# Will this change to a Trainium2 kernel pass its check?

The kernel runs 3 model parts in a row (unet, rnnt, qwen05) on the 8 cores of one Trainium2 chip. It is written with Tile and Bass and kept as a source tree under src/, which a build step joins into one file. The check builds it, runs it in the instruction-level simulator with the race detector on, and compares the outputs with a reference. The source before the change passes.

## The change

~~~diff
--- a/src/common/exchange.py
+++ b/src/common/exchange.py
@@ -1,12 +1,14 @@
+from src.common.order import behind
 from src.common.shapes import CORES
 ALL = [list(range(CORES))]
-def gather(k, dst, src, pattern, stream="main", **sizes):
-    _send(k, dst, src, stream, sizes, repeat=pattern)
+def gather(k, dst, src, pattern, stream="main", after=None, **sizes):
+    _send(k, dst, src, stream, sizes, after, repeat=pattern)
 def scatter(k, dst, src, pattern, stream="main", **sizes):
-    _send(k, dst, src, stream, sizes, rearrange=pattern)
-def _send(k, dst, src, stream, sizes, **word):
+    _send(k, dst, src, stream, sizes, None, rearrange=pattern)
+def _send(k, dst, src, stream, sizes, after, **word):
     with k.tc.collective(replica_groups=ALL, shared_outs=[dst], sems=1, stream=stream) as cc:
         (recv,) = cc.sems
         inc = cc.remote_dma_broadcast_einops(dst, src, remote_sem=recv, sizes=sizes or None, **word)
+        behind(k, cc.last_trigger.ins, after)
         cc.wait_inc(recv, inc, acquire=[dst])
 
--- a/src/common/output.py
+++ b/src/common/output.py
@@ -1,5 +1,4 @@
 from src.common.exchange import gather
-from src.common.order import queued
 from src.common.shapes import BF16, CORES, P, RUN
 class Rows:
     def __init__(self, k, n, part, own, ch):
@@ -11,12 +10,11 @@
         for t in range(tiles):
             k.nc.tensor.transpose(ps[:, t, :], y[:, t, :], k.consts.ident[:])
         k.nc.vector.tensor_copy(self.rows[:], ps[:].rearrange("p t c -> p (t c)"))
-    def send(self):
+    def send(self, after=None):
         self.every = self.k.nc.dram_tensor(self.name, [self.own // RUN, CORES, RUN, self.ch], BF16)
-        gather(self.k, self.every[:, :, :, :], self.rows[:], "R (i s) c -> S i R s c", stream="rows", s=RUN)
-    def store(self, engine, after=None):
+        gather(self.k, self.every[:, :, :, :], self.rows[:], "R (i s) c -> S i R s c", stream="rows", after=after, s=RUN)
+    def store(self, engine):
         first = self.own * CORES * int(self.part or 0)
         out = self.k.outs[self.n][first : first + self.own * CORES, :].rearrange("(i r s) c -> i r s c", r=CORES, s=RUN)
-        dma = engine.dma_start(out=out, in_=self.every[:, :, :, :])
-        queued(self.k, dma.ins, after)
+        engine.dma_start(out=out, in_=self.every[:, :, :, :])
 
--- a/src/qwen/attention.py
+++ b/src/qwen/attention.py
@@ -18,14 +18,14 @@
         self.mix, self.p, self.tot, self.pt = k.sb(f"q_mix{h}", [P, PER, OWN], BF16), {}, {}, {}
     def scores(self, i, g):
         k, nc, h, part = self.k, self.k.nc, self.h, slice(g * D, g * D + D)
-        w, ps = h * EACH + i, k.ps("qs_ps", [ROWS, WINDOWS, CORES, RUN], bank=4 + g)
+        w, ps = h * EACH + i, k.ps("qs_ps", [ROWS, WINDOWS, CORES, RUN], bank=4 - 2 * i + g)
         heads = self.q[part, i].rearrange("p m s -> p (m s)")
         for b in range(h + 1):
             n = EACH if b < h else i + 1
             nc.tensor.matmul(ps[:, b * EACH : b * EACH + n], lhsT=heads, rhs=self.keys[b][part, :n], start=b == 0, stop=False, skip_group_check=True)
         nc.tensor.matmul(ps[:, w], lhsT=self.spread, rhs=self.mask, start=False, stop=True, skip_group_check=True)
-        self.p[i, g] = k.sb(f"qp{g}", [ROWS, WINDOWS * P], BF16)
-        self.tot[i, g] = exponents(k, "qw", ps[:, : w + 1].rearrange("q i r s -> q (i r s)"), self.p[i, g][:, : (w + 1) * P], g)
+        self.p[i, g] = k.sb(f"qp{h}{i}{g}", [ROWS, WINDOWS * P], BF16)
+        self.tot[i, g] = exponents(k, "qw", ps[:, : w + 1].rearrange("q i r s -> q (i r s)"), self.p[i, g][:, : (w + 1) * P], f"{i}{g}")
     def turned(self, i, g):
         k = self.k
         k.nc.vector.reciprocal(out=self.tot[i, g][:], in_=self.tot[i, g][:])
@@ -46,11 +46,14 @@
         for i in range(EACH):
             for g in range(GROUPS):
                 self.scores(i, g)
-            yield
+        yield
+        for i in range(EACH):
             for g in range(GROUPS):
                 self.turned(i, g)
+            if i:
+                self.mixed(i - 1)
             yield
-            self.mixed(i)
+        self.mixed(EACH - 1)
         yield
 def add_attention(k, l, h, x, mix, name):
     nc, out = k.nc, k.sb(name, [P, TILES, OWN], F32)
--- a/src/qwen/feed.py
+++ b/src/qwen/feed.py
@@ -3,11 +3,11 @@
 from src.common.norm import over_rows, over_tiles
 from src.common.shapes import ACT, ALU, BF16, CORES, F32, P
 from src.qwen.config import OWN, TILES, TOKENS, UNIT_TILES
-from src.qwen.project import row_factor
+from src.qwen.project import row_factor, squares_summed
 def spread_rows(k, l, h, x, vec):
     nc, xg, out = k.nc, k.sb(f"q_xg{h}", [P, TILES, OWN], F32), k.sb(f"q_h{h}", [P, TILES, OWN], BF16)
     nc.gpsimd.tensor_tensor(out=xg[:], in0=x[:], in1=over_rows(vec["g_m", l], OWN), op=ALU.mult)
-    factor = row_factor(k, h, x, bank=5)
+    factor = row_factor(k, h, squares_summed(k, h, x, bank=5))
     nc.vector.tensor_tensor(out=out[:], in0=xg[:], in1=over_tiles(factor[:], TILES), op=ALU.mult)
     every = k.sb(f"h_all{h}", [P, CORES, TILES * OWN], BF16)
     gather(k, every[:], out[:].rearrange("p t n -> p (t n)"), "R p f -> S p R f", stream=f"rows_of_{h}")
@@ -26,7 +26,7 @@
         nc.vector.tensor_tensor(out=hid[:size, m, :], in0=gate[:size], in1=flat[:, 1], op=ALU.mult)
         if m == 0:
             k.stream.window(f"units{l}{h}", mm)
-        yield
+        yield mm
 def shares(k, l, h, hid):
     nc, w = k.nc, k.stream[f"qwen_down{l}"]
     part = k.sb(f"part{h}", [P, CORES, TILES * OWN], BF16)
--- a/src/qwen/layer.py
+++ b/src/qwen/layer.py
@@ -7,7 +7,7 @@
 from src.qwen.rows import first_rows, result
 class Qwen:
     def __init__(self, k, pid):
-        self.k, self.x, self.queries, self.every, self.sent, self.parts = k, [None] * HALVES, {}, {}, {}, {}
+        self.k, self.x, self.queries, self.every, self.sent, self.parts, self.first = k, [None] * HALVES, {}, {}, {}, {}, {}
         self.tables = load.Tables(k, pid)
         self.keys, self.values = ([[None] * HALVES for _ in range(LAYERS)] for _ in range(2))
     def prepare(self):
@@ -16,7 +16,9 @@
     def begin(self, h, y1):
         self.x[h] = first_rows(self.k, h, y1)
     def project(self, l, h):
-        self.queries[h], self.every[h] = project_half(self.k, l, h, self.x[h], self.vec, self.tables)
+        if l:
+            self.settle(h)
+        self.queries[h], self.every[h] = yield from project_half(self.k, l, h, self.x[h], self.vec, self.tables)
     def attend(self, l, h):
         k, q, every = self.k, self.queries[h], self.every[h]
         self.keys[l][h], self.values[l][h], first = every, *value_tiles(k, h, every)
@@ -27,9 +29,14 @@
         yield
         self.sent[h] = spread_rows(k, l, h, self.x[h], self.vec)
         yield
+    def side(self, l, h):
+        yield from self.project(l, h)
+        yield from self.attend(l, h)
     def feed(self, l, h):
         hid = self.k.sb(f"hid{h}", [P, len(UNIT_TILES), TOKENS], BF16)
-        yield from units(self.k, l, h, self.sent[h], hid)
+        for mm in units(self.k, l, h, self.sent[h], hid):
+            self.first.setdefault(f"units{l}{h}", mm)
+            yield
         self.parts[h] = yield from shares(self.k, l, h, hid)
     def settle(self, h):
         self.x[h] = add_shares(self.k, h, self.x[h], self.parts[h], f"q_xa{h}")
--- a/src/qwen/plan.py
+++ b/src/qwen/plan.py
@@ -6,11 +6,13 @@
     ITEMS += [(f"{name}{h}", size) for name, size in (
         ("q_xa", 896), ("q_xb", 896), ("q_xg", 896), ("q_sq", 448), ("q_v", 128), ("q_y", 128), ("q_t", 128), ("q_h", 448),
         ("kv_t", 256), ("kv_b", 128), ("k_cos", 128), ("k_sin", 128), ("kv_send", 128), ("kv_all", 1024), ("v_keys", 512),
-        ("q_q", 448), ("q_mix", 448), ("q_pair", 256), ("h_all", 3584), ("hid", 2560), ("qp", 1024), ("qpt", 896), ("qw_max", 32), ("qw_sum", 32), ("gate", 1024), ("rows1", 1280))]
+        ("q_q", 448), ("q_mix", 448), ("q_pair", 256), ("h_all", 3584), ("hid", 2560), ("qp", 1024), ("qpt", 896), ("qw_max0", 32), ("qw_sum0", 32), ("qw_max1", 32), ("qw_sum1", 32), ("gate", 1024), ("rows1", 1280))]
 ITEMS += [("q_f", 896), ("q_b", 448), ("q_cos", 896), ("q_sin", 896)]
 PLAN = lay(*SHARED, [(f"{name}{h}", 3584) for h in range(2) for name in ("part", "parts")]) | lay(*REST, ITEMS)
 for h in range(2):
     PLAN[f"q_out{h}"] = PLAN[f"q_h{h}"]
     PLAN[f"rows2{h}"] = PLAN[f"h_all{h}"]
     PLAN[f"v_flat{h}"] = PLAN[f"q_xg{h}"]
+    for g in range(2):
+        PLAN[f"qp{h}0{g}"], PLAN[f"qp{h}1{g}"] = PLAN[f"qp{g}"], PLAN[f"hid{h}"] + 1024 * g
 
--- a/src/qwen/project.py
+++ b/src/qwen/project.py
@@ -3,13 +3,14 @@
 from src.common.norm import column_sums, over_rows, over_tiles, rsqrt
 from src.common.shapes import ACT, ALU, BF16, CORES, D, F32, P
 from src.qwen.config import CH, EACH, EPS, OWN, PER, RUN, TILES
-def row_factor(k, h, x, bank):
-    nc, sq = k.nc, k.sb(f"q_sq{h}", [P, TILES, OWN], BF16)
-    nc.scalar.activation(out=sq[:], in_=x[:], func=ACT.Square)
-    tot = column_sums(k, "rms_ps", sq, bank)
+def squares_summed(k, h, x, bank):
+    sq = k.sb(f"q_sq{h}", [P, TILES, OWN], BF16)
+    k.nc.scalar.activation(out=sq[:], in_=x[:], func=ACT.Square)
+    return column_sums(k, "rms_ps", sq, bank)
+def row_factor(k, h, tot):
     v, y, t = (k.sb(f"{n}{h}", [P, OWN], F32) for n in ("q_v", "q_y", "q_t"))
-    nc.vector.tensor_scalar(out=v[:], in0=tot[:], scalar1=1.0 / CH, scalar2=EPS, op0=ALU.mult, op1=ALU.add)
-    rsqrt(nc, y[:], v[:], t[:])
+    k.nc.vector.tensor_scalar(out=v[:], in0=tot[:], scalar1=1.0 / CH, scalar2=EPS, op0=ALU.mult, op1=ALU.add)
+    rsqrt(k.nc, y[:], v[:], t[:])
     return y
 def rotate(k, names, x, trig, rot, ps, out, like):
     nc, n = k.nc, x.shape[1]
@@ -18,15 +19,12 @@
     nc.gpsimd.tensor_tensor(out=a[:], in0=x, in1=over_tiles(trig[:, 0], n), op=ALU.mult)
     nc.vector.tensor_tensor(out=b[:], in0=ps, in1=over_tiles(trig[:, 1], n), op=ALU.mult)
     nc.vector.tensor_tensor(out=out, in0=like(a[:]), in1=like(b[:]), op=ALU.add)
-def keys_values(k, l, h, xg, factor, vec, trig, rot):
+def keys_values(k, l, h, ps, factor, vec, trig, rot):
     nc = k.nc
-    ps = k.ps("kv_ps", [P, 2, OWN], bank=5)
-    for n, name in enumerate("kv"):
-        project(nc, ps[:, n, :], k.stream[f"qwen_{name}{l}"], 0, xg)
     t, b, send = k.sb(f"kv_t{h}", [P, 2, OWN], F32), k.sb(f"kv_b{h}", [P, 1, OWN], BF16), k.sb(f"kv_send{h}", [P, 2, OWN], BF16)
     nc.vector.tensor_tensor(out=t[:], in0=ps[:], in1=over_tiles(factor[:], 2), op=ALU.mult)
     nc.vector.tensor_scalar(out=b[:, 0, :], in0=t[:, 0, :], scalar1=vec["b_k", l], scalar2=None, op0=ALU.add)
-    nc.vector.tensor_scalar(out=send[:, 1, :], in0=t[:, 1, :], scalar1=vec["b_v", l], scalar2=None, op0=ALU.add)
+    nc.scalar.activation(out=send[:, 1, :], in_=t[:, 1, :], func=ACT.Identity, bias=vec["b_v", l], scale=1.0)
     rot_ps = k.ps("krot_ps", [P, 1, OWN], bank=6)
     rotate(k, (f"k_cos{h}", f"k_sin{h}"), b[:], trig[:, 0:2], rot, rot_ps[:], send[:, 0:1, :], lambda v: v)
     every = k.sb(f"kv_all{h}", [P, CORES, 2 * OWN], BF16)
@@ -38,12 +36,9 @@
         n = tiles.stop - tiles.start
         k.nc.vector.tensor_tensor(out=f[out, odd : 7 : 2, :], in0=ps[src, tiles, :], in1=over_tiles(factor[src, :], n), op=ALU.mult)
     return f
-def queries(k, l, h, xg, factor, vec, trig, rot):
-    nc, ps = k.nc, k.ps("q_ps", [P, TILES, OWN], bank=7)
-    for m in range(TILES):
-        project(nc, ps[:, m, :], k.stream[f"qwen_q{l}"], m, xg)
+def queries(k, l, h, ps, factor, vec, trig, rot):
     f, b, q = pair_heads(k, ps, factor), k.sb("q_b", [P, PER, OWN], BF16), k.sb(f"q_q{h}", [P, EACH, PER, RUN], BF16)
-    nc.vector.tensor_tensor(out=b[:], in0=f[:], in1=over_rows(vec["b_q", l], OWN), op=ALU.add)
+    k.nc.vector.tensor_tensor(out=b[:], in0=f[:], in1=over_rows(vec["b_q", l], OWN), op=ALU.add)
     rot_ps = k.ps("qrot_ps", [P, PER, OWN], bank=6)
     rotate(k, ("q_cos", "q_sin"), b[:], trig[:, 2:4], rot, rot_ps[:], q[:].rearrange("p i m s -> p m i s"),
            lambda v: v.rearrange("p m (i s) -> p m i s", i=EACH))
@@ -51,8 +46,18 @@
 def project_half(k, l, h, x, vec, tables):
     xg = k.sb(f"q_xg{h}", [P, TILES, OWN], BF16)
     k.nc.vector.tensor_tensor(out=xg[:], in0=x[:], in1=over_rows(vec["g_a", l], OWN), op=ALU.mult)
-    factor = row_factor(k, h, x, bank=7)
+    kv_ps, q_ps = k.ps("kv_ps", [P, 2, OWN], bank=5), k.ps("q_ps", [P, TILES, OWN], bank=7)
+    for n, name in enumerate("kv"):
+        project(k.nc, kv_ps[:, n, :], k.stream[f"qwen_{name}{l}"], 0, xg)
+    tot = squares_summed(k, h, x, bank=6)
+    for m in range(TILES):
+        project(k.nc, q_ps[:, m, :], k.stream[f"qwen_q{l}"], m, xg)
+    factor = row_factor(k, h, tot)
+    yield
     trig = tables.trig[:, :, h * OWN : (h + 1) * OWN]
-    every = keys_values(k, l, h, xg, factor, vec, trig, tables.rot)
-    return queries(k, l, h, xg, factor, vec, trig, tables.rot), every
+    every = keys_values(k, l, h, kv_ps, factor, vec, trig, tables.rot)
+    yield
+    q = queries(k, l, h, q_ps, factor, vec, trig, tables.rot)
+    yield
+    return q, every
 
--- a/src/schedule.py
+++ b/src/schedule.py
@@ -10,6 +10,7 @@
 from src.unet.load import loads as unet_loads
 from src.windows import WINDOWS
 A, B = 0, 1
+WOVEN = "sm sm sm smm sm sm sm sm s"
 def run(k):
     pid = k.nc.partition_id()
     k.stream = Stream(k, unet_loads(k.ins) + rnnt_loads(k.ins) + qwen_loads(k.ins), WINDOWS)
@@ -28,29 +29,22 @@
         rows0.send()
         through(rnnt.finish(A))
         qwen.begin(A, rnnt.y1[A])
-        qwen.project(0, A)
+        through(qwen.project(0, A))
         rnnt.steps(2, 4)
         weave(qwen.attend(0, A), rnnt.finish(B), "ms ms ms ms mmm")
         qwen.begin(B, rnnt.y1[B])
-        qwen.project(0, B)
         rows0.store(k.nc.sync)
-        weave(qwen.feed(0, A), qwen.attend(0, B), "mmm s m s m s m s m s")
+        weave(qwen.feed(0, A), qwen.side(0, B), WOVEN)
         for rows in rnnt.rows:
-            rows.send()
-        qwen.settle(A)
-        qwen.project(1, A)
-        weave(qwen.feed(0, B), qwen.attend(1, A), "mm s m s m s m s m s m s")
+            rows.send(after=qwen.first["units00"])
+        weave(qwen.feed(0, B), qwen.side(1, A), WOVEN)
         for rows in rnnt.rows:
             rows.store(k.nc.sync)
-        qwen.settle(B)
-        qwen.project(1, B)
-        weave(qwen.feed(1, A), qwen.attend(1, B), "mmm s m s m s m s m s")
+        weave(qwen.feed(1, A), qwen.side(1, B), WOVEN)
         qwen.settle(A)
         ends = [qwen.result(A)]
-        chain = qwen.feed(1, B)
-        next(chain)
-        ends[0].send()
-        through(chain)
+        through(qwen.feed(1, B))
+        ends[0].send(after=qwen.first["units11"])
         ends[0].store(k.nc.sync)
         qwen.settle(B)
         ends.append(qwen.result(B))
~~~

## Review

The diff maps qp{h}1{g} onto hid{h} plus 1024*g in src/qwen/plan.py and moves score banks to 4 - 2*i + g in src/qwen/attention.py. The attention code decides how long each score tile and each bank stays in use. Which instructions write and read p, tot, pt and the banks, and in what order do they come?

~~~text
$ cat -n src/qwen/attention.py | sed -n '1,70p'
1	from src.common.matmul import accumulate, project
2	from src.common.shapes import ALU, BF16, CORES, D, F32, P
3	from src.common.softmax import divided, exponents, turn
4	from src.qwen.config import EACH, GROUPS, OWN, PER, ROWS, RUN, TILES, WINDOWS
5	def value_tiles(k, h, every):
6	    nc, ps = k.nc, k.ps("vt_ps", [P, EACH, P], bank=6, dtype=BF16)
7	    flat, out = k.sb(f"v_flat{h}", [P, EACH, CORES, RUN], BF16), k.sb(f"v_keys{h}", [P, EACH, P], BF16)
8	    first = nc.gpsimd.tensor_copy(flat[:], every[:, :, 1, :].rearrange("p r (i s) -> p i r s", i=EACH))
9	    for i in range(EACH):
10	        nc.tensor.transpose(ps[:, i, :], flat[:, i].rearrange("p r s -> p (r s)"), k.consts.ident[:])
11	    nc.vector.tensor_copy(out[:], ps[:])
12	    return out, first
13	class Attention:
14	    def __init__(self, k, h, q, keys, values, tables):
15	        self.k, self.h, self.q, self.values = k, h, q, values
16	        self.keys = [every[:, :, 0, :].rearrange("p r (i s) -> p i r s", s=RUN) for every in keys]
17	        self.spread, self.mask = tables.spread[:].rearrange("s m t -> s (m t)"), tables.mask[:].rearrange("s (r t) -> s r t", r=CORES)
18	        self.mix, self.p, self.tot, self.pt = k.sb(f"q_mix{h}", [P, PER, OWN], BF16), {}, {}, {}
19	    def scores(self, i, g):
20	        k, nc, h, part = self.k, self.k.nc, self.h, slice(g * D, g * D + D)
21	        w, ps = h * EACH + i, k.ps("qs_ps", [ROWS, WINDOWS, CORES, RUN], bank=4 + g)
22	        heads = self.q[part, i].rearrange("p m s -> p (m s)")
23	        for b in range(h + 1):
24	            n = EACH if b < h else i + 1
25	            nc.tensor.matmul(ps[:, b * EACH : b * EACH + n], lhsT=heads, rhs=self.keys[b][part, :n], start=b == 0, stop=False, skip_group_check=True)
26	        nc.tensor.matmul(ps[:, w], lhsT=self.spread, rhs=self.mask, start=False, stop=True, skip_group_check=True)
27	        self.p[i, g] = k.sb(f"qp{g}", [ROWS, WINDOWS * P], BF16)
28	        self.tot[i, g] = exponents(k, "qw", ps[:, : w + 1].rearrange("q i r s -> q (i r s)"), self.p[i, g][:, : (w + 1) * P], g)
29	    def turned(self, i, g):
30	        k = self.k
31	        k.nc.vector.reciprocal(out=self.tot[i, g][:], in_=self.tot[i, g][:])
32	        self.pt[i, g] = k.sb(f"qpt{g}", [P, WINDOWS, ROWS], BF16)
33	        turn(k, self.p.pop((i, g)), self.h * EACH + i + 1, k.ps("qpt_ps", [P, WINDOWS, ROWS], bank=6, dtype=BF16), self.pt[i, g],
34	             k.nc.vector.tensor_copy if g else k.nc.scalar.copy)
35	    def mixed(self, i):
36	        k, w = self.k, self.h * EACH + i
37	        ps, pair = k.ps("qmix_ps", [ROWS, GROUPS, D], bank=7), k.sb(f"q_pair{self.h}", [ROWS, GROUPS, D], BF16)
38	        for g in range(GROUPS):
39	            accumulate(k.nc, ps[:, g, :], ((self.pt[i, g][:, j, :], self.values[j // EACH][:, j % EACH, g * D : g * D + D]) for j in range(w + 1)))
40	        for g in range(GROUPS):
41	            divided(k, pair[:, g, :], ps[:, g, :], self.tot[i, g][:])
42	        back = k.ps("qback_ps", [P, ROWS], bank=7, dtype=BF16)
43	        k.nc.tensor.transpose(back[:], pair[:].rearrange("q g d -> q (g d)"), k.consts.ident[:ROWS, :ROWS])
44	        self.last = k.nc.scalar.copy(self.mix[:, :, i * RUN : (i + 1) * RUN], back[:].rearrange("p (m s) -> p m s", m=PER))
45	    def run(self):
46	        for i in range(EACH):
47	            for g in range(GROUPS):
48	                self.scores(i, g)
49	            yield
50	            for g in range(GROUPS):
51	                self.turned(i, g)
52	            yield
53	            self.mixed(i)
54	        yield
55	def add_attention(k, l, h, x, mix, name):
56	    nc, out = k.nc, k.sb(name, [P, TILES, OWN], F32)
57	    ps = k.ps("qo_ps", [P, TILES, OWN], bank=4)
58	    for m in range(TILES):
59	        project(nc, ps[:, m, :], k.stream[f"qwen_o{l}"], m, mix)
60	    nc.vector.tensor_tensor(out=out[:], in0=ps[:], in1=x[:], op=ALU.add)
61	    return out
~~~

Lines 29-54 show turned(1, g) taking k.sb("qpt{g}") again; in the changed run() this precedes mixed(0), which reads pt[0, g] at line 39. Lines 19-28 take banks and qp tiles per call. Hazards named: pt[0, g] overwritten or released early, qp on hid bytes, shared banks, send order. Where are sb and ps defined and what do they do with a repeated name?

~~~text
$ grep -rnE 'def sb|def ps|def lay|PLAN|qpt|release|class |arena|alloc' src
src/qwen/layer.py:8:class Qwen:
src/qwen/plan.py:1:from src.common.arena import ACTS, lay
src/qwen/plan.py:9:        ("q_q", 448), ("q_mix", 448), ("q_pair", 256), ("h_all", 3584), ("hid", 2560), ("qp", 1024), ("qpt", 896), ("qw_max", 32), ("qw_sum", 32), ("gate", 1024), ("rows1", 1280))]
src/qwen/plan.py:11:PLAN = lay(*SHARED, [(f"{name}{h}", 3584) for h in range(2) for name in ("part", "parts")]) | lay(*REST, ITEMS)
src/qwen/plan.py:13:    PLAN[f"q_out{h}"] = PLAN[f"q_h{h}"]
src/qwen/plan.py:14:    PLAN[f"rows2{h}"] = PLAN[f"h_all{h}"]
src/qwen/plan.py:15:    PLAN[f"v_flat{h}"] = PLAN[f"q_xg{h}"]
src/qwen/attention.py:13:class Attention:
src/qwen/attention.py:32:        self.pt[i, g] = k.sb(f"qpt{g}", [P, WINDOWS, ROWS], BF16)
src/qwen/attention.py:33:        turn(k, self.p.pop((i, g)), self.h * EACH + i + 1, k.ps("qpt_ps", [P, WINDOWS, ROWS], bank=6, dtype=BF16), self.pt[i, g],
src/qwen/load.py:54:class Tables:
src/main.py:1:from src.common.arena import Arena
src/main.py:9:PLAN = consts.PLAN | unet_plan.PLAN | rnnt_plan.PLAN | qwen_plan.PLAN
src/main.py:17:    with tc.sbuf_pool(name="arena", bufs=1) as sbuf, tc.psum_pool(name="banks", bufs=1) as psum:
src/main.py:18:        run(Kernel(tc, ins, outs, Arena(sbuf, psum, PLAN)))
src/common/section.py:4:    return [{e: k.tc.alloc_semaphore(f"lane{n}_{e}") for e in ENGINES} for n in range(LANES)]
src/common/section.py:5:class Section:
src/common/output.py:4:class Rows:
src/common/arena.py:6:def lay(start, end, items):
src/common/arena.py:12:class Arena:
src/common/arena.py:15:    def sb(self, name, shape, dtype=F32, at=None):
src/common/arena.py:18:    def ps(self, name, shape, bank, dtype=F32):
src/common/stream.py:1:from src.common.arena import RING, lay
src/common/stream.py:12:class Load:
src/common/stream.py:22:class Stream:
src/common/stream.py:26:        self.sems = [k.tc.alloc_semaphore(f"stream_{n}") for n in range(SEMS)]
src/common/batch.py:3:    sem = k.tc.alloc_semaphore(name)
src/common/consts.py:1:from src.common.arena import KEEP, lay
src/common/consts.py:3:PLAN = lay(*KEEP, [("ident", 256), ("half", 256), ("ones", 256), ("twice", 256), ("b_in", 256), ("warm", 32), ("unet_vec", 272), ("unet_vec_rows", 256), ("rnnt_vec", 256), ("rnnt_vec_rows", 256),
src/common/consts.py:5:class Consts:
src/common/kernel.py:2:class Kernel:
src/common/kernel.py:3:    def __init__(self, tc, ins, outs, arena):
src/common/kernel.py:4:        self.tc, self.nc, self.ins, self.outs, self.arena = tc, tc.nc, ins, outs, arena
src/common/kernel.py:8:    def sb(self, *args, **kw):
src/common/kernel.py:9:        return self.arena.sb(*args, **kw)
src/common/kernel.py:10:    def ps(self, *args, **kw):
src/common/kernel.py:11:        return self.arena.ps(*args, **kw)
src/rnnt/layer.py:7:class Rnnt:
src/rnnt/mlp.py:14:def layer_norm(k, x, vec):
src/rnnt/plan.py:1:from src.common.arena import lay
(51 lines in all)
~~~

The list places sb and ps in src/common/arena.py lines 15-18, forwarded by src/common/kernel.py lines 8-11, with pools opened at src/main.py line 17 with bufs=1. src/qwen/plan.py line 9 gives one qpt of 896 bytes per group. What does each allocation at an occupied address do, and how is a bank named?

~~~text
$ cat -n src/common/arena.py | sed -n '1,40p'
1	from src.common.shapes import F32, P, nbytes
2	RING = 0, 154368
3	KEEP = 154368, 158528
4	ACTS = 158528, 212480
5	BANK = 2048
6	def lay(start, end, items):
7	    out, at = {}, start
8	    for name, size in items:
9	        out[name], at = at, at + (size + 31) // 32 * 32
10	    assert at <= end, f"plan needs {at - end} bytes more"
11	    return out
12	class Arena:
13	    def __init__(self, sbuf, psum, plan):
14	        self.sbuf, self.psum, self.plan = sbuf, psum, plan
15	    def sb(self, name, shape, dtype=F32, at=None):
16	        at = self.plan[name] if at is None else at
17	        return self.sbuf.tile(list(shape), dtype, name=name, tag=name, offset=at)
18	    def ps(self, name, shape, bank, dtype=F32):
19	        cols = 1
20	        for n in shape[1:]:
21	            cols *= n
22	        assert shape[0] <= P and bank * BANK + cols * nbytes(dtype) <= 8 * BANK, name
23	        return self.psum.tile(list(shape), dtype, name=name, tag=f"{name}{bank}", offset=bank * BANK)
~~~

Line 17 of src/common/arena.py passes name as tag plus a fixed offset, line 23 uses name and bank as tag; both pools have bufs=1. So a second qpt0 falls on the first while pt[0, 0] is still to be read by mixed(0). How do the libraries describe reuse of a tag or of overlapping offsets?

~~~text
$ grep -rnE '(releas|rotat|reus|stale|overlap|deadlock|evict).*(tile|tag|slot|pool|offset|buf)|(tile|tag|slot|pool|offset).*(releas|rotat|reus|stale|overlap|deadlock|evict)' docs
(library or docs, not printed)
~~~

The grep pointed to docs/trainium-docs/programming-models/02-tile.md lines 36, 48 and 246: overlapping offsets get waits added, and a release depends on all of a tile's accessors. In the qpt case, mixed(0) reads after the new qpt tile is written. What does the passage around line 48 say about a later access of an earlier tile?

~~~text
$ cat -n docs/trainium-docs/programming-models/02-tile.md | sed -n '30,66p'
(library or docs, not printed)
~~~

Line 48 of 02-tile.md, on tiles placed with offset=, says that the first write to a tile waits for the final use of every tile written earlier to the same bytes; so the write of the new qpt0 waits for mixed(0), placed later. Whether that is a cycle depends on engine order. src/main.py line 17, found beside the pools, is read: is the order fixed by the program or left to the scheduler?

~~~text
$ cat -n src/main.py | sed -n '1,45p'
1	from src.common.arena import Arena
2	from src.common import consts
3	from src.common.kernel import Kernel
4	from src.schedule import run
5	from src.qwen import plan as qwen_plan
6	from src.rnnt import plan as rnnt_plan
7	from src.unet import plan as unet_plan
8	ALL = ("core_a", "core_b", "hbm")
9	PLAN = consts.PLAN | unet_plan.PLAN | rnnt_plan.PLAN | qwen_plan.PLAN
10	def input_shard_spec():
11	    return {
12	        "qwen05_w_gate": (None, None, ALL),
13	        "qwen05_w_up": (None, None, ALL),
14	        "qwen05_w_down": (None, ALL, None),
15	    }
16	def tile_stack_unet_rnnt_qwen05_kernel(tc, ins, outs):
17	    with tc.sbuf_pool(name="arena", bufs=1) as sbuf, tc.psum_pool(name="banks", bufs=1) as psum:
18	        run(Kernel(tc, ins, outs, Arena(sbuf, psum, PLAN)))
~~~

The earlier grep over docs pointed to 02-tile.md line 246 and to docs/SKILL.md line 167, which names tc.manual_schedule for an engine that a trace shows held up by the order the scheduler picked. With src/main.py line 17 being read for the pools, the scheduler's rule is still open. Where do the pages say whether a later instruction of the same engine may be scheduled first?

~~~text
$ grep -rnE 'manual_schedule|program order|priorit|Deadlock detected|ready (list|queue|instr)|reorder' docs/trainium-docs/programming-models/02-tile.md
(library or docs, not printed)
~~~

src/main.py line 17 shows two bufs=1 pools and no order setting. 02-tile.md line 110 lets the default scheduler reorder; lines 184 and 206 say that a manual_schedule region keeps written order on each engine it lists, and that the compile stops where the pool slot one instruction lacks is freed only by a later one on its own engine. src/schedule.py is in the diff: does it open such a region around attend and side, and for which engines?

~~~text
$ cat -n src/schedule.py | sed -n '1,62p'
1	from src.common.consts import Consts
2	from src.common.order import by_hand
3	from src.common.stream import Stream
4	from src.common.weave import through, weave
5	from src.qwen.layer import Qwen
6	from src.qwen.load import loads as qwen_loads
7	from src.rnnt.layer import Rnnt
8	from src.rnnt.load import loads as rnnt_loads
9	from src.unet.layer import Unet
10	from src.unet.load import loads as unet_loads
11	from src.windows import WINDOWS
12	A, B = 0, 1
13	def run(k):
14	    pid = k.nc.partition_id()
15	    k.stream = Stream(k, unet_loads(k.ins) + rnnt_loads(k.ins) + qwen_loads(k.ins), WINDOWS)
16	    with by_hand(k):
17	        k.consts = Consts(k)
18	        unet, rnnt, qwen = Unet(k, pid), Rnnt(k, pid), Qwen(k, pid)
19	        unet.begin()
20	        unet.prepare()
21	        unet.first()
22	        rnnt.prepare()
23	        qwen.prepare()
24	        y0, rows0 = unet.run()
25	        rnnt.begin(y0)
26	        rnnt.steps(0, 2)
27	        rows0.turn(y0)
28	        rows0.send()
29	        through(rnnt.finish(A))
30	        qwen.begin(A, rnnt.y1[A])
31	        qwen.project(0, A)
32	        rnnt.steps(2, 4)
33	        weave(qwen.attend(0, A), rnnt.finish(B), "ms ms ms ms mmm")
34	        qwen.begin(B, rnnt.y1[B])
35	        qwen.project(0, B)
36	        rows0.store(k.nc.sync)
37	        weave(qwen.feed(0, A), qwen.attend(0, B), "mmm s m s m s m s m s")
38	        for rows in rnnt.rows:
39	            rows.send()
40	        qwen.settle(A)
41	        qwen.project(1, A)
42	        weave(qwen.feed(0, B), qwen.attend(1, A), "mm s m s m s m s m s m s")
43	        for rows in rnnt.rows:
44	            rows.store(k.nc.sync)
45	        qwen.settle(B)
46	        qwen.project(1, B)
47	        weave(qwen.feed(1, A), qwen.attend(1, B), "mmm s m s m s m s m s")
48	        qwen.settle(A)
49	        ends = [qwen.result(A)]
50	        chain = qwen.feed(1, B)
51	        next(chain)
52	        ends[0].send()
53	        through(chain)
54	        ends[0].store(k.nc.sync)
55	        qwen.settle(B)
56	        ends.append(qwen.result(B))
57	        ends[1].send()
58	        ends[1].store(k.nc.scalar)
~~~

Line 16 of src/schedule.py puts lines 17-58 under by_hand(k), imported on line 2 from src/common/order.py; the read lines do not show which engines it covers. The diff also imports behind from that file. What do by_hand and behind do, and how do turn and exponents in src/common/softmax.py, imported by attention.py, use engines?

~~~text
$ grep -rnE '^(def|from|import) |^    |manual_schedule|engines|issue_after' src/common/order.py
1:from contextlib import contextmanager
2:from concourse import mybir
5:def behind(k, ins, other):
6:    if other is not None:
7:        k.tc.add_manual_dep(ins, other.ins.name, SYNC, reason="held back")
8:def queued(k, ins, other):
9:    if other is not None and not k.by_hand:
10:        k.tc.add_manual_dep(ins, other.ins.name, QUEUE, reason="queued")
12:def by_hand(k):
13:    e = mybir.EngineType
14:    with k.tc.manual_schedule(engines={e.PE, e.Activation, e.DVE, e.SP}):
15:        k.by_hand = True
16:        yield
17:        k.by_hand = False
~~~

Lines 13-14 of order.py keep written order on PE, Activation, DVE and SP, and behind adds a SYNC dependency. So turned(1, g) stands ahead of mixed(0) on PE. src/common/softmax.py is imported on line 3 of attention.py. On which engine does turn fill the bank, and which call reads it into pt?

~~~text
$ cat -n src/common/softmax.py | sed -n '1,40p'
1	from src.common.shapes import ACT, ALU, AX, F32
2	def exponents(k, name, scores, p, slot):
3	    nc, rows = k.nc, scores.shape[0]
4	    low, tot = (k.sb(f"{name}_{n}{slot}", [rows, 1], F32) for n in ("max", "sum"))
5	    nc.vector.tensor_reduce(out=low[:], in_=scores, axis=AX.X, op=ALU.max, negate=True)
6	    nc.scalar.activation(out=p, in_=scores, func=ACT.Exp, bias=low[:], scale=1.0, accum_out=tot[:])
7	    return tot
8	def turn(k, p, blocks, ps, out, copy):
9	    rows = p.shape[0]
10	    for b in range(blocks):
11	        k.nc.tensor.transpose(ps[:, b, :], p[:, b * 128 : b * 128 + 128], k.consts.ident[:rows, :rows])
12	    copy(out[:, :blocks, :], ps[:, :blocks, :])
13	def divided(k, out, mixed, tot):
14	    k.nc.vector.tensor_scalar(out=out, in0=mixed, scalar1=tot, scalar2=None, op0=ALU.mult)
~~~

turn fills the bank by tensor.transpose at line 11 of softmax.py and line 12 drains it into pt, by scalar.copy for g = 0 per attention.py lines 33-34. Bank 6 thus joins the loop if mixed(0) runs on the same engine. What is EACH, and which engine call does accumulate, imported on attention.py line 1, make when reading pt?

~~~text
$ grep -rnE '\bEACH\b.*=|HALVES\b.*=|def accumulate|nc\.tensor\.matmul' src
src/qwen/config.py:3:RUN, WINDOWS, HALVES = 16, 4, 2
src/qwen/config.py:4:EACH = WINDOWS // HALVES
src/qwen/project.py:17:    nc.tensor.matmul(ps, lhsT=rot, rhs=x, start=True, stop=True)
src/qwen/attention.py:6:    nc, ps = k.nc, k.ps("vt_ps", [P, EACH, P], bank=6, dtype=BF16)
src/qwen/attention.py:21:        w, ps = h * EACH + i, k.ps("qs_ps", [ROWS, WINDOWS, CORES, RUN], bank=4 + g)
src/qwen/attention.py:25:            nc.tensor.matmul(ps[:, b * EACH : b * EACH + n], lhsT=heads, rhs=self.keys[b][part, :n], start=b == 0, stop=False, skip_group_check=True)
src/qwen/attention.py:26:        nc.tensor.matmul(ps[:, w], lhsT=self.spread, rhs=self.mask, start=False, stop=True, skip_group_check=True)
src/qwen/attention.py:33:        turn(k, self.p.pop((i, g)), self.h * EACH + i + 1, k.ps("qpt_ps", [P, WINDOWS, ROWS], bank=6, dtype=BF16), self.pt[i, g],
src/common/norm.py:14:        k.nc.tensor.matmul(ps[:], lhsT=k.consts.ones[:], rhs=x[:, t, :], start=t == 0, stop=t == tiles - 1)
src/common/warm.py:10:        mm = k.nc.tensor.matmul(ps[:], lhsT=k.consts.ident[:], rhs=rhs, start=True, stop=True)
src/common/matmul.py:1:def accumulate(nc, out, pairs, last=False):
src/common/matmul.py:3:    all_of_them = [nc.tensor.matmul(out, lhsT=lhsT, rhs=rhs, start=n == 0, stop=n == len(pairs) - 1) for n, (lhsT, rhs) in enumerate(pairs)]
src/common/groupnorm.py:18:        nc.tensor.matmul(part, lhsT=member[:, j * P : (j + 1) * P], rhs=member[:, lo * P : hi * P], start=True, stop=True)
src/common/groupnorm.py:39:            mm = nc.tensor.matmul(ps[:, j], lhsT=groups[:, i, j - i + 1, :], rhs=every[:, :, :, :, i], start=i == near[0], stop=i == near[-1])
src/rnnt/steps.py:28:                k.nc.tensor.matmul(out, lhsT=b_in[:], rhs=pick, start=pair == 0, stop=False, skip_group_check=True)
src/rnnt/steps.py:39:                    k.nc.tensor.matmul(ps[:, j, slot * OWN : (slot + 1) * OWN], lhsT=block(k, "in", t, slot, u), rhs=x2[:, t, :],
src/rnnt/steps.py:53:                    mm = self.k.nc.tensor.matmul(self.batches[n][:, j, at : at + RUN], lhsT=block(self.k, "back", t, slot, u), rhs=self.state[:, t, :],
src/unet/attention.py:15:            k.nc.tensor.matmul(ps[:, lo:hi], lhsT=self.q[part, j, :], rhs=keys[:, lo:hi], start=True, stop=True)
src/unet/resnet.py:35:                    mm = nc.tensor.matmul(out, lhsT=k.stream[f"{name}_{tap}"][:, t, m * P : (m + 1) * P],
~~~

EACH is WINDOWS // HALVES = 4 // 2 = 2, so turned(1, g) does run before mixed(0); accumulate at matmul.py line 3 issues tensor.matmul. Line 246 of 02-tile.md names the release record of a tile. In the library source, does a new tile on occupied bytes wait for accessors traced after its allocation, or does the old tile end at that allocation?

~~~text
$ grep -rnE 'BassTileRelease|[Dd]eadlock detected|def .*release.*tile|tile.*released before|use.after.release' lib/concourse
(library or docs, not printed)
~~~

The grep placed release records in tile_scheduler.py line 74 and a slot-wait deadlock message at line 145; it did not show whether a tile ends at reallocation. Lines 48 and 184 of 02-tile.md decide instead. The qp-on-hid bytes, score banks 2 and 3, and the later sends stay unread. Does the build find the qpt cycle?

## Verdict

1. The diff changes run() in src/qwen/attention.py: turned(1, g) for both groups now precedes mixed(0). EACH is 4 // 2 = 2.
2. Before, mixed(0) read pt[0, g] before turned(1, g) took qpt{g} again. Now two tiles per group are wanted at once, but attention.py line 32 names both qpt{g}, and src/common/arena.py line 17 gives one tag and offset in a bufs=1 pool (main.py line 17).
3. By 02-tile.md line 48, the write of the second qpt0 (scalar.copy, attention.py line 34) waits for the last use of the first: the matmul of mixed(0), at attention.py line 39 and matmul.py line 3.
4. order.py lines 13-14 keep written order on PE. Ahead of mixed(0) stand the transposes of turned(1, 1) (softmax.py line 11). They fill qpt_ps in bank 6, so they wait for the copy of turned(1, 0) to drain it (softmax.py line 12).
5. Cycle: copy of turned(1, 0) waits for mixed(0); mixed(0) stands behind the transposes of turned(1, 1); those wait for the copy. 02-tile.md line 206 states the stop for a slot freed only later on the same engine; this loop runs over two engines, so a stop of the compile is likely.
6. Open: qp{h}1{g} on hid{h} and whether the RNNT plan uses bytes there, banks 2 and 3 against other users, and the new send orders. A bad read is likely only if the old tile ended at reallocation, which was not read in lib. The cycle weighs most.

Forecast: deadlock.

## The check

~~~text
tile_stack_unet_rnnt_qwen05.py: 42 modules, 1212 lines
E   concourse.bass_interp.DeadlockException: Deadlock detected!
E   Tile kv_all0_3147 (needed by I-3148, InstRemoteDMABroadcastHostgenTriggerAnt from src/common/exchange.py:9) is waiting for a slot of tag 'kv_all0' (without tag= or offset=, a tile's tag is its name) of pool 'arena' (bufs=1); all of that tag's slots are held by kv_all0_1883.
E   Tile parts0_2970 (needed by I-2972, InstRemoteDMABroadcastHostgenTriggerAnt from src/common/exchange.py:9) is waiting for a slot of tag 'parts0' (without tag= or offset=, a tile's tag is its name) of pool 'arena' (bufs=1); live tiles on the bytes of that tag's free slots: r_x1_2223.
E   Tile qpt_ps_2280 (needed by I-2281, InstMatmult from src/common/softmax.py:11) is waiting for a slot of tag 'qpt_ps6' of pool 'banks' (bufs=1); all of that tag's slots are held by qpt_ps_2274.
E   Tile qpt0_2273 (needed by I-2277, InstTensorCopy from src/common/softmax.py:12) is waiting for a slot of tag 'qpt0' (without tag= or offset=, a tile's tag is its name) of pool 'arena' (bufs=1); all of that tag's slots are held by qpt0_2253.
E   If the tiles on a line above must be live at the same time, raise bufs= for their tag or give some of them another tag.
E   If tiles on the same bytes must be live at the same time, give one of them other bytes, for example with offset= or a larger ring window.
Core 0 deadlocked waiting for tile slot kv_all0_3147 (space=SB, bytes=131072, tag=Some("kv_all0_arena_95")) in I-3148
Core 0 deadlocked waiting for tile slot parts0_2970 (space=SB, bytes=458752, tag=Some("parts0_arena_95")) in I-2972
Core 0 deadlocked waiting for tile slot qpt_ps_2280 (space=PSUM, bytes=262144, tag=Some("qpt_ps6_banks_98")) in I-2281
Core 0 deadlocked waiting for tile slot qpt0_2273 (space=SB, bytes=114688, tag=Some("qpt0_arena_95")) in I-2277
(cores stuck: [0]; every core's waits and its program are in check.log)
1 failed
~~~

## Finding the cause

The build refused the kernel: qpt0_2273 waits for the slot held by qpt0_2253, and qpt_ps_2280 for qpt_ps_2274, which matches the forecast cycle; parts0 waits behind r_x1_2223. The second qpt pair needs other bytes. Which bytes does src/qwen/plan.py offer, and which extents do SHARED and REST give them?

~~~text
$ cat -n src/qwen/plan.py | sed -n '1,20p'
1	from src.common.arena import ACTS, lay
2	SHARED = ACTS[0], ACTS[0] + 14976
3	REST = SHARED[1], ACTS[1]
4	ITEMS = []
5	for h in range(2):
6	    ITEMS += [(f"{name}{h}", size) for name, size in (
7	        ("q_xa", 896), ("q_xb", 896), ("q_xg", 896), ("q_sq", 448), ("q_v", 128), ("q_y", 128), ("q_t", 128), ("q_h", 448),
8	        ("kv_t", 256), ("kv_b", 128), ("k_cos", 128), ("k_sin", 128), ("kv_send", 128), ("kv_all", 1024), ("v_keys", 512),
9	        ("q_q", 448), ("q_mix", 448), ("q_pair", 256), ("h_all", 3584), ("hid", 2560), ("qp", 1024), ("qpt", 896), ("qw_max0", 32), ("qw_sum0", 32), ("qw_max1", 32), ("qw_sum1", 32), ("gate", 1024), ("rows1", 1280))]
10	ITEMS += [("q_f", 896), ("q_b", 448), ("q_cos", 896), ("q_sin", 896)]
11	PLAN = lay(*SHARED, [(f"{name}{h}", 3584) for h in range(2) for name in ("part", "parts")]) | lay(*REST, ITEMS)
12	for h in range(2):
13	    PLAN[f"q_out{h}"] = PLAN[f"q_h{h}"]
14	    PLAN[f"rows2{h}"] = PLAN[f"h_all{h}"]
15	    PLAN[f"v_flat{h}"] = PLAN[f"q_xg{h}"]
16	    for g in range(2):
17	        PLAN[f"qp{h}0{g}"], PLAN[f"qp{h}1{g}"] = PLAN[f"qp{g}"], PLAN[f"hid{h}"] + 1024 * g
~~~

src/qwen/plan.py lines 6-11 put q_f, q_cos and q_sin, 896 bytes each, at the end of REST, and one qpt of 896 bytes per group. The rotation tiles are candidates for the second pair. src/rnnt/plan.py, listed by the first grep, may share these bytes: where do the RNNT tiles lie, r_x1 included?

~~~text
$ cat -n src/rnnt/plan.py | sed -n '1,30p'
1	from src.common.arena import lay
2	from src.qwen.plan import SHARED
3	FIRST = [("h_init", 160), ("cell", 320), ("hc_rows", 1280), ("y0", 960)]
4	ITEMS = FIRST + [("trail", 640)] + [(f"{n}{b}", size) for b in range(2) for n, size in (("sig", 576), ("tan", 192), ("prod", 192), ("tcell", 192))]
5	ITEMS += [("r_x0", 640), ("r_x1", 640), ("r_xb", 320), ("r_c", 640), ("r_sq", 320), ("r_v", 128), ("r_y", 128), ("r_t", 128), ("r_h", 320), ("r_hid", 640)]
6	ITEMS += [("r_out0", 320), ("r_out1", 320)]
7	PLAN = lay(*SHARED, ITEMS)
8	PLAN["x_twice"] = PLAN["r_x1"]
~~~

src/rnnt/plan.py line 7 lays its tiles in SHARED, below REST, so q_cos and q_sin share no bytes with them; r_x1 lies under parts0 there. The changed kernel also holds kv_ps and q_ps across yields, woven with feed. Which other banks are used in src, and where are q_cos, q_sin and hid named?

~~~text
$ grep -rnE 'bank|q_cos|q_sin|"hid|hid\{' src
src/qwen/layer.py:36:        hid = self.k.sb(f"hid{h}", [P, len(UNIT_TILES), TOKENS], BF16)
src/qwen/feed.py:10:    factor = row_factor(k, h, squares_summed(k, h, x, bank=5))
src/qwen/feed.py:18:        ps = k.ps("unit_ps", [P, 2, CORES, OWN], bank=m % 2)
src/qwen/feed.py:36:        ps = k.ps("wd_ps", [P, 2, CORES, OWN], bank=2 + a // 2 % 2)
src/qwen/feed.py:48:    nc, tot = k.nc, k.ps("tot_ps", [P, TILES * OWN], bank=6)
src/qwen/project.py:6:def squares_summed(k, h, x, bank):
src/qwen/project.py:9:    return column_sums(k, "rms_ps", sq, bank)
src/qwen/project.py:28:    rot_ps = k.ps("krot_ps", [P, 1, OWN], bank=6)
src/qwen/project.py:42:    rot_ps = k.ps("qrot_ps", [P, PER, OWN], bank=6)
src/qwen/project.py:43:    rotate(k, ("q_cos", "q_sin"), b[:], trig[:, 2:4], rot, rot_ps[:], q[:].rearrange("p i m s -> p m i s"),
src/qwen/project.py:49:    kv_ps, q_ps = k.ps("kv_ps", [P, 2, OWN], bank=5), k.ps("q_ps", [P, TILES, OWN], bank=7)
src/qwen/project.py:52:    tot = squares_summed(k, h, x, bank=6)
src/qwen/plan.py:9:        ("q_q", 448), ("q_mix", 448), ("q_pair", 256), ("h_all", 3584), ("hid", 2560), ("qp", 1024), ("qpt", 896), ("qw_max0", 32), ("qw_sum0", 32), ("qw_max1", 32), ("qw_sum1", 32), ("gate", 1024), ("rows1", 1280))]
src/qwen/plan.py:10:ITEMS += [("q_f", 896), ("q_b", 448), ("q_cos", 896), ("q_sin", 896)]
src/qwen/plan.py:17:        PLAN[f"qp{h}0{g}"], PLAN[f"qp{h}1{g}"] = PLAN[f"qp{g}"], PLAN[f"hid{h}"] + 1024 * g
src/qwen/attention.py:6:    nc, ps = k.nc, k.ps("vt_ps", [P, EACH, P], bank=6, dtype=BF16)
src/qwen/attention.py:21:        w, ps = h * EACH + i, k.ps("qs_ps", [ROWS, WINDOWS, CORES, RUN], bank=4 - 2 * i + g)
src/qwen/attention.py:33:        turn(k, self.p.pop((i, g)), self.h * EACH + i + 1, k.ps("qpt_ps", [P, WINDOWS, ROWS], bank=6, dtype=BF16), self.pt[i, g],
src/qwen/attention.py:37:        ps, pair = k.ps("qmix_ps", [ROWS, GROUPS, D], bank=7), k.sb(f"q_pair{self.h}", [ROWS, GROUPS, D], BF16)
src/qwen/attention.py:42:        back = k.ps("qback_ps", [P, ROWS], bank=7, dtype=BF16)
src/qwen/attention.py:60:    ps = k.ps("qo_ps", [P, TILES, OWN], bank=4)
src/qwen/load.py:29:    ps = k.ps("trig_ps", [P, 2, own], bank=6, dtype=BF16)
src/qwen/load.py:58:        self.vec, self.trig, self.rot = columns(k, "qwen_vec", self.vec_rows, bank=7), trig(k, self.trig_rows), rotation(k)
src/main.py:17:    with tc.sbuf_pool(name="arena", bufs=1) as sbuf, tc.psum_pool(name="banks", bufs=1) as psum:
src/common/norm.py:10:def column_sums(k, name, x, bank):
src/common/norm.py:12:    ps = k.ps(name, [P, rows], bank=bank)
src/common/warm.py:7:    ps = k.ps("warm_ps", [P, 4, P], bank=BANK, dtype=F32)
src/common/output.py:6:    def turn(self, y, bank=7):
src/common/output.py:9:        ps = k.ps("out_ps", [self.own, tiles, P], bank=bank, dtype=BF16)
src/common/arena.py:18:    def ps(self, name, shape, bank, dtype=F32):
src/common/arena.py:22:        assert shape[0] <= P and bank * BANK + cols * nbytes(dtype) <= 8 * BANK, name
src/common/arena.py:23:        return self.psum.tile(list(shape), dtype, name=name, tag=f"{name}{bank}", offset=bank * BANK)
src/common/vectors.py:17:def columns(k, name, loaded, bank):
src/common/vectors.py:20:    ps = k.ps("vec_ps", [P, P], bank=bank, dtype=BF16)
src/common/groupnorm.py:16:        ps = k.ps("groups_ps", [P, 3, P], bank=j % 4)
src/common/groupnorm.py:32:def group_scale(k, every, groups, gain, bias, count, eps, bank):
src/common/groupnorm.py:34:    ps = k.ps("gn_ps", [P, tiles, CORES, 2, 2], bank=bank)
src/rnnt/layer.py:11:        self.vec = columns(self.k, "rnnt_vec", self.vec_rows, bank=7)
src/rnnt/mlp.py:8:    ps = k.ps("ro_ps", [P, TILES, HALF], bank=5)
src/rnnt/mlp.py:18:    tot = column_sums(k, "ln_ps", xb, bank=6)
(60 lines in all)
~~~

q_cos and q_sin are named in project.py line 43 and plan.py line 10 among the lines shown; the list of 60 was cut at 40, so it is not complete. It shows wd_ps in banks 2 and 3 at feed.py line 36, the banks of the second score pair. Does shares keep wd_ps live across a yield?

~~~text
$ cat -n src/qwen/feed.py | sed -n '12,56p'
12	    every = k.sb(f"h_all{h}", [P, CORES, TILES * OWN], BF16)
13	    gather(k, every[:], out[:].rearrange("p t n -> p (t n)"), "R p f -> S p R f", stream=f"rows_of_{h}")
14	    return every
15	def units(k, l, h, every, hid):
16	    nc, rows = k.nc, every[:].rearrange("p r (t n) -> p t r n", t=TILES)
17	    for m, size in enumerate(UNIT_TILES):
18	        ps = k.ps("unit_ps", [P, 2, CORES, OWN], bank=m % 2)
19	        for n, name in enumerate(("gate", "up")):
20	            w = k.stream[f"qwen_{name}{l}"]
21	            mm = accumulate(nc, ps[:size, n], ((w[:, t, m * P : m * P + size], rows[:, t]) for t in range(TILES)))
22	        gate = k.sb(f"gate{m % 2}", [P, TOKENS], F32)
23	        flat = ps[:size].rearrange("p n r t -> p n (r t)")
24	        nc.scalar.activation(out=gate[:size], in_=flat[:, 0], func=ACT.Tanh, scale=0.5)
25	        nc.vector.scalar_tensor_tensor(out=gate[:size], in0=gate[:size], scalar=1.0, in1=flat[:, 0], op0=ALU.add, op1=ALU.mult)
26	        nc.vector.tensor_tensor(out=hid[:size, m, :], in0=gate[:size], in1=flat[:, 1], op=ALU.mult)
27	        if m == 0:
28	            k.stream.window(f"units{l}{h}", mm)
29	        yield mm
30	def shares(k, l, h, hid):
31	    nc, w = k.nc, k.stream[f"qwen_down{l}"]
32	    part = k.sb(f"part{h}", [P, CORES, TILES * OWN], BF16)
33	    by_tile = part[:].rearrange("p r (t n) -> p t r n", t=TILES)
34	    for a in range(0, TILES, 2):
35	        b = min(a + 2, TILES)
36	        ps = k.ps("wd_ps", [P, 2, CORES, OWN], bank=2 + a // 2 % 2)
37	        for m in range(a, b):
38	            accumulate(nc, ps[:, m - a], ((w[:size, t, m * P : (m + 1) * P], hid[:size, t].rearrange("p (r n) -> p r n", r=CORES))
39	                                          for t, size in enumerate(UNIT_TILES)))
40	        (nc.scalar.copy if a // 2 % 2 else nc.vector.tensor_copy)(by_tile[:, a:b], ps[:, : b - a])
41	        if b < TILES:
42	            yield
43	    parts = k.sb(f"parts{h}", [P, CORES, TILES * OWN], BF16)
44	    scatter(k, parts[:], part[:], "R p S f -> S p R f", stream=f"parts{h}")
45	    yield
46	    return parts
47	def add_shares(k, h, x, parts, name):
48	    nc, tot = k.nc, k.ps("tot_ps", [P, TILES * OWN], bank=6)
49	    accumulate(nc, tot[:], ((k.consts.half[:], parts[:, r, :]) for r in range(CORES)))
50	    out = k.sb(name, [P, TILES, OWN], F32)
51	    nc.vector.tensor_tensor(out=out[:], in0=tot[:].rearrange("p (t n) -> p t n", t=TILES), in1=x[:], op=ALU.add)
52	    return out
~~~

Lines 36-40 of feed.py open and drain wd_ps before the yield of line 42, and attention.py drains each score bank through exponents before its yield, so those users of banks 2 and 3 do not straddle. attend(0, A) is woven with rnnt.finish(B) instead. Which banks do the RNNT tiles hold, and across which yields?

~~~text
$ grep -rnE 'k\.ps\(|bank|BANK|yield|def |batches' src/rnnt
src/rnnt/layer.py:8:    def __init__(self, k, pid):
src/rnnt/layer.py:10:    def prepare(self):
src/rnnt/layer.py:11:        self.vec = columns(self.k, "rnnt_vec", self.vec_rows, bank=7)
src/rnnt/layer.py:13:    def begin(self, y0):
src/rnnt/layer.py:14:        self.x, self.batches = y0, biases(self.k, self.b_in)
src/rnnt/layer.py:15:        drive(self.k, self.batches, y0)
src/rnnt/layer.py:17:        self.recurrence = Recurrence(self.k, self.batches, self.state, self.cell, self.trail)
src/rnnt/layer.py:18:    def steps(self, first, last):
src/rnnt/layer.py:20:    def finish(self, h):
src/rnnt/layer.py:22:        yield
src/rnnt/layer.py:23:        normed = yield from layer_norm(self.k, x, self.vec)
src/rnnt/layer.py:24:        yield
src/rnnt/layer.py:25:        self.y1[h], rows = yield from mlp(self.k, h, x, normed, self.vec)
src/rnnt/mlp.py:6:def add_states(k, h, x, trail, vec):
src/rnnt/mlp.py:8:    ps = k.ps("ro_ps", [P, TILES, HALF], bank=5)
src/rnnt/mlp.py:14:def layer_norm(k, x, vec):
src/rnnt/mlp.py:18:    tot = column_sums(k, "ln_ps", xb, bank=6)
src/rnnt/mlp.py:20:    yield
src/rnnt/mlp.py:23:    var = column_sums(k, "ln_ps", sq, bank=6)
src/rnnt/mlp.py:28:    yield
src/rnnt/mlp.py:33:def mlp(k, n, x, h, vec):
src/rnnt/mlp.py:36:        ps = k.ps("up_ps", [P, half, HALF], bank=5 + a)
src/rnnt/mlp.py:42:    yield
src/rnnt/mlp.py:44:    ps = k.ps("down_ps", [P, TILES, HALF], bank=7)
src/rnnt/steps.py:5:BANK = 512
src/rnnt/steps.py:6:def first_state(k, hc_rows):
src/rnnt/steps.py:8:    ps = k.ps("hc_ps", [P, TILES, 2 * RUN], bank=6, dtype=BF16)
src/rnnt/steps.py:15:def block(k, name, t, slot, u):
src/rnnt/steps.py:18:def biases(k, b_in):
src/rnnt/steps.py:19:    batches, rows = [], 4 * TILES
src/rnnt/steps.py:21:        ps = k.ps(f"gates{n}", [P, len(us), BANK], bank=us[0])
src/rnnt/steps.py:29:        batches.append(ps)
src/rnnt/steps.py:30:    return batches
src/rnnt/steps.py:31:def drive(k, batches, x):
src/rnnt/steps.py:35:    for ps, us in zip(batches, BATCHES):
src/rnnt/steps.py:42:    def __init__(self, k, batches, state, cell, trail):
src/rnnt/steps.py:43:        self.k, self.batches, self.first, self.state, self.cell, self.trail = k, batches, state, state, cell, trail
src/rnnt/steps.py:48:    def add(self, n, i, tiles, last):
src/rnnt/steps.py:53:                    mm = self.k.nc.tensor.matmul(self.batches[n][:, j, at : at + RUN], lhsT=block(self.k, "back", t, slot, u), rhs=self.state[:, t, :],
src/rnnt/steps.py:56:    def update(self, s, n, i, gates_ready):
(47 lines in all)
~~~

The list gives banks 5, 6, 7 and 5 + a to the RNNT finish steps at mlp.py lines 8, 18, 23, 36 and 44; it does not show whether ln_ps or up_ps outlive the yields at lines 20 and 42. The changed attend reaches bank 6 at other steps than before. Which of these tiles are read only after a yield?

~~~text
$ cat -n src/rnnt/mlp.py | sed -n '6,54p'
6	def add_states(k, h, x, trail, vec):
7	    nc, out, rows = k.nc, k.sb(f"r_x{h}", [P, TILES, HALF], F32), slice(h * HALF, (h + 1) * HALF)
8	    ps = k.ps("ro_ps", [P, TILES, HALF], bank=5)
9	    for m in range(TILES):
10	        project(nc, ps[:, m, :], k.stream["rnnt_o"], m, trail[:, :, rows])
11	    nc.gpsimd.tensor_tensor(out=out[:], in0=x[:, :, rows], in1=over_rows(vec["b_o"], HALF), op=ALU.add)
12	    nc.vector.scalar_tensor_tensor(out=out[:], in0=ps[:], scalar=0.5, in1=out[:], op0=ALU.mult, op1=ALU.add)
13	    return out
14	def layer_norm(k, x, vec):
15	    nc = k.nc
16	    xb, c = k.sb("r_xb", [P, TILES, HALF], BF16), k.sb("r_c", [P, TILES, HALF], F32)
17	    nc.vector.tensor_copy(xb[:], x[:])
18	    tot = column_sums(k, "ln_ps", xb, bank=6)
19	    nc.vector.scalar_tensor_tensor(out=c[:], in0=over_tiles(tot[:], TILES), scalar=-1.0 / CH, in1=x[:], op0=ALU.mult, op1=ALU.add)
20	    yield
21	    sq = k.sb("r_sq", [P, TILES, HALF], BF16)
22	    nc.scalar.activation(out=sq[:], in_=c[:], func=ACT.Square)
23	    var = column_sums(k, "ln_ps", sq, bank=6)
24	    v, y, t = (k.sb(n, [P, HALF], F32) for n in ("r_v", "r_y", "r_t"))
25	    nc.vector.tensor_scalar(out=v[:], in0=var[:], scalar1=1.0 / CH, scalar2=EPS, op0=ALU.mult, op1=ALU.add)
26	    nc.gpsimd.tensor_tensor(out=c[:], in0=c[:], in1=over_rows(vec["g_m"], HALF), op=ALU.mult)
27	    rsqrt(nc, y[:], v[:], t[:])
28	    yield
29	    nc.vector.tensor_tensor(out=c[:], in0=c[:], in1=over_tiles(y[:], TILES), op=ALU.mult)
30	    h = k.sb("r_h", [P, TILES, HALF], BF16)
31	    nc.vector.tensor_tensor(out=h[:], in0=c[:], in1=over_rows(vec["b_m"], HALF), op=ALU.add)
32	    return h
33	def mlp(k, n, x, h, vec):
34	    nc, hid, half = k.nc, k.sb("r_hid", [P, HID // P, HALF], BF16), HID // P // 2
35	    for a in range(2):
36	        ps = k.ps("up_ps", [P, half, HALF], bank=5 + a)
37	        for m in range(half):
38	            project(nc, ps[:, m, :], k.stream["rnnt_mup"], a * half + m, h)
39	        part, bias = hid[:, a * half : (a + 1) * half, :], vec["b_mup"][:, a * half : (a + 1) * half]
40	        nc.vector.tensor_tensor(out=part, in0=ps[:], in1=over_rows(bias, HALF), op=ALU.add)
41	        nc.vector.tensor_scalar(out=part, in0=part, scalar1=0.0, scalar2=None, op0=ALU.max)
42	    yield
43	    nc.gpsimd.tensor_tensor(out=x[:], in0=x[:], in1=over_rows(vec["b_mdown"], HALF), op=ALU.add)
44	    ps = k.ps("down_ps", [P, TILES, HALF], bank=7)
45	    for m in range(TILES):
46	        project(nc, ps[:, m, :], k.stream["rnnt_mdown"], m, hid)
47	    y1 = k.sb(f"r_out{n}", [P, TILES, HALF], BF16)
48	    nc.vector.tensor_tensor(out=y1[:], in0=ps[:], in1=x[:], op=ALU.add)
49	    rows = Rows(k, 1, n, HALF, CH)
50	    rows.turn(y1)
51	    return y1, rows
~~~

mlp.py shows no PSUM tile straddling a yield: each is drained in the step that opens it, lines 8-12, 18-19, 23-25, 36-41 and 44-51. The cycle is thus put down to the qpt tags, and the tiles of src/rnnt/plan.py lie in SHARED. Does the build order the kernel once the second qpt pair lies on q_cos and q_sin?

The message names qpt0_2273, written by the copy at src/common/softmax.py line 12, waiting for the tag slot held by qpt0_2253, and qpt_ps_2280 waiting for qpt_ps_2274. The changed run() in src/qwen/attention.py calls turned(1, 0) and turned(1, 1) before mixed(0). The copy of turned(1, 0) needs the one qpt0 slot, which mixed(0) frees by its matmuls at line 39. Those stand on PE behind the transposes of turned(1, 1), which wait for bank 6, still held for that copy. order.py line 14 keeps this written order. The call mixed(i - 1) placed after turned(i, g) set it off, with no second qpt pair. The waits of parts0 and kv_all0 are likely consequences.

~~~diff
--- a/src/qwen/attention.py
+++ b/src/qwen/attention.py
@@ -29,7 +29,7 @@
     def turned(self, i, g):
         k = self.k
         k.nc.vector.reciprocal(out=self.tot[i, g][:], in_=self.tot[i, g][:])
-        self.pt[i, g] = k.sb(f"qpt{g}", [P, WINDOWS, ROWS], BF16)
+        self.pt[i, g] = k.sb(f"qpt{i}{g}", [P, WINDOWS, ROWS], BF16)
         turn(k, self.p.pop((i, g)), self.h * EACH + i + 1, k.ps("qpt_ps", [P, WINDOWS, ROWS], bank=6, dtype=BF16), self.pt[i, g],
              k.nc.vector.tensor_copy if g else k.nc.scalar.copy)
     def mixed(self, i):
--- a/src/qwen/plan.py
+++ b/src/qwen/plan.py
@@ -15,4 +15,5 @@
     PLAN[f"v_flat{h}"] = PLAN[f"q_xg{h}"]
     for g in range(2):
         PLAN[f"qp{h}0{g}"], PLAN[f"qp{h}1{g}"] = PLAN[f"qp{g}"], PLAN[f"hid{h}"] + 1024 * g
+        PLAN[f"qpt0{g}"], PLAN[f"qpt1{g}"] = PLAN[f"qpt{g}"], PLAN[("q_cos", "q_sin")[g]]
 
~~~

The build likely orders the kernel and the check passes: both qpt pairs are live together on separate bytes, and q_cos and q_sin are drained by the sum in rotate before the scores. The remaining doubt is the unread order of sends and weight windows.

~~~text
tile_stack_unet_rnnt_qwen05.py: 42 modules, 1213 lines
Relative error of output 0 in the simulator: 2.865e-03
Relative error of output 1 in the simulator: 3.731e-03
Relative error of output 2 in the simulator: 4.201e-03
1 passed
~~~

The fix was run again with one part left out at a time (lines of the changed kernel):
- src/qwen/attention.py:32: needed; without it: E   concourse.bass_interp.DeadlockException: Deadlock detected!
- src/qwen/plan.py:18: needed; without it: E   KeyError: 'qpt00'

## Why

In the changed src/qwen/attention.py, run() calls turned(1, 0) and turned(1, 1) before mixed(0), which reads the first qpt pair. The copy of turned(1, 0) needs the qpt0 slot still held for mixed(0); on PE, mixed(0) stands behind the transposes of turned(1, 1), and these wait for qpt_ps in bank 6, which that copy drains. The build named both waits, qpt0_2273 and qpt_ps_2280. With a second qpt pair on q_cos and q_sin the check passed; without the edit at line 32 a deadlock came again. Leaving out the plan line gave only a KeyError, so the runs do not isolate tag from bytes, nor bank 6's share. Here one qpt slot per group held with mixed(0) before turned(1, g) and failed with mixed(0) after it; two slots per group held with that later order.

Read before the verdict: src/qwen/attention.py:1-70, src/common/arena.py:1-40, docs/trainium-docs/programming-models/02-tile.md:30-66, src/main.py:1-45, src/schedule.py:1-62, src/common/softmax.py:1-40.
